# Will this change to a Trainium2 kernel pass its check?

The kernel runs 3 model parts in a row (wan, longf, mobilellm) on the 8 cores of one Trainium2 chip. It is written with Tile and Bass and kept as a source tree under src/, which a build step joins into one file. The check builds it, runs it in the instruction-level simulator with the race detector on, and compares the outputs with a reference. The source before the change passes.

## The change

~~~diff
--- a/src/common/exchange.py
+++ b/src/common/exchange.py
@@ -78,6 +78,17 @@
                 engine.wait_ge(t.line.sent, t.leave)
             engine.clobber_nop([engine.lower_ap(s if _is_ap(s) else s[:]) for s in srcs])
             engine.nop().then_inc(gone, 1)
+    def clear(self, tiles):
+        cleared = self.local("cleared")
+        with self.tc.tile_critical(done={(cleared, 1): tiles}):
+            for t in tiles:
+                last = self.nc.gpsimd.memset(t[:], 0.0)
+            last.then_inc(cleared, 1)
+            self.nc.gpsimd.wait_ge(cleared, 1)
+    def hello(self, arena):
+        dst, src = arena.next("hello"), arena.next("hello")
+        self.nc.gpsimd.memset(src[:], 0.0)
+        return self.swap("hello", dst, src)
     def swap(self, name, dst, src, line=None):
         return self.post(name, lambda r: [Send(r ^ 1, dst[:], src[:])], [dst], [src], line=line)
     def pair_lines(self, n):
--- a/src/longf/qkv.py
+++ b/src/longf/qkv.py
@@ -4,10 +4,8 @@
 from src.longf.config import KT, OWN, SCALE, T, TILE
 RING = (0, 1, 2, 3)
 def halo_buffers(ctx):
-    a, nc = ctx.arena, ctx.nc
-    ctx.l_k_in, ctx.l_v_in = ([a.next(n) for _ in range(2)] for n in ("l_k_in", "l_v_in"))
-    for t in (*ctx.l_k_in, *ctx.l_v_in):
-        nc.gpsimd.memset(t[:], 0.0)
+    ctx.l_k_in, ctx.l_v_in = ([ctx.arena.next(n) for _ in range(2)] for n in ("l_k_in", "l_v_in"))
+    ctx.net.clear([*ctx.l_k_in, *ctx.l_v_in])
 def _halo(ctx, name, own, dst):
     def table(r):
         g, s = divmod(r, 2)
--- a/src/mobilellm/layer.py
+++ b/src/mobilellm/layer.py
@@ -12,8 +12,7 @@
     yield
 def clear_first(ctx):
     ctx.m_kv_in = [ctx.arena.next("m_kv_in") for _ in range(3)]
-    for t in ctx.m_kv_in:
-        ctx.nc.gpsimd.memset(t[:], 0.0)
+    ctx.net.clear(ctx.m_kv_in)
 def clear_shares(ctx):
     ctx.nc.gpsimd.memset(ctx.arena["m_both"][:], 0.0)
 def send_third(ctx, c):
--- a/src/schedule.py
+++ b/src/schedule.py
@@ -20,6 +20,7 @@
 from src.wan import layer as wan
 from src.wan import output as wan_output
 from src.wan import plan as wan_plan
+from src.wan import start as wan_start
 def run(tc, ins, outs, sbuf, psum):
     nc = tc.nc
     stages = wan_plan.STAGES + longf_plan.STAGES + mobilellm_plan.STAGES
@@ -28,6 +29,7 @@
     ctx.net, ctx.tables = Net(tc), Tables(nc)
     holds = [nc.dram_tensor(f"y{i}_hold", shape, BF16) for i, shape in enumerate(([1024, 1536], [640, 768]))]
     with tc.manual_schedule():
+        wan_start.tokens(ctx)
         ctx.rank = nc.partition_id()
         ctx.stream = Stream(tc, arena, wan_plan.loads(ins, ctx.rank) + longf_plan.loads(ins) + mobilellm_plan.loads(ins), "w_up.4")
         ctx.consts = consts.Consts(ctx)
--- a/src/wan/layer.py
+++ b/src/wan/layer.py
@@ -2,31 +2,24 @@
 from src.wan import attention, cross, ffn, ln1, mod, proj, reduce, source, start
 from src.wan.config import HEADS, T
 from src.wan.proj import TURN
-def begin(ctx, clear_first, fetch_more):
-    a = ctx.arena
+def begin(ctx):
     start.inputs(ctx)
     mod.activate(ctx)
-    clear_first(ctx)
-    ctx.stream.ahead(3)
+    ctx.stream.ahead(2)
+    ctx.net.hello(ctx.arena)
     start.vectors(ctx)
-    ctx.stream.ahead(4)
-    start.source_vectors(ctx)
-    start.memory_rows(ctx)
-    ctx.stream.ahead(3)
-    start.more_vectors(ctx)
-    fetch_more()
     ctx.consts.cast()
     mod.condition(ctx)
-    res = [a.next("x0h") for _ in range(2)]
     for t in range(2):
         ln1.stats(ctx, t)
-    ln1.normalize(ctx, 0)
-    drain(mod.own_part(ctx, ["w_mod_a"]))
-    ln1.normalize(ctx, 1)
+    norm, own = [ln1.normalize(ctx, t) for t in range(2)], mod.own_part(ctx, ["w_mod_a"])
+    play((norm[0], 1), (norm[1], 1), (own, None))
+    ctx.stream.hold(ctx.net, ctx.mod_sent[2])
+    ctx.stream.ahead(3)
+    play((norm[0], None), (norm[1], None))
     start.products(ctx)
     drain(mod.land(ctx, 0, ctx.nc.tensor))
     ln1.modulate(ctx)
-    return res
 def after_keys(ctx, res):
     start.rotary(ctx)
     yield
@@ -35,7 +28,7 @@
         yield
     start.source_products(ctx)
     yield
-def keys(ctx):
+def keys(ctx, fetch_more):
     a, nc, vec = ctx.arena, ctx.nc, ctx.vecs["early"]
     sq, sums = a.next("sq"), []
     def done(j, xg):
@@ -45,6 +38,13 @@
     yield from proj.heads(ctx, "w_k", lambda k: a["hT"][:, :, k, :], lambda i: vec.col("g_kn", i), lambda i: a["bg"][:, 6 + i:7 + i],
                           lambda i: vec.col("b_k", i), sq, done)
     t = proj.post_key_sums(ctx, "kstat", sq, "kstat", "kstat_in")
+    ctx.stream.hold(ctx.net, t)
+    ctx.stream.ahead(2)
+    start.memory_rows(ctx)
+    start.source_vectors(ctx)
+    ctx.stream.ahead(3)
+    start.more_vectors(ctx)
+    fetch_more()
     yield
     rk = a.next("rk")
     proj.key_scale(ctx, "kstat", t, "kstat", "kstat_in", rk)
@@ -53,10 +53,11 @@
         nc.vector.tensor_mul(a["k_own"][:, 2 * j:2 * j + 2, :], sums[j][:], wide)
     ctx.k_sent = ctx.net.gather("k", *ctx.k_in, a["k_own"])
     yield
-def values(ctx):
+def values(ctx, clear_first):
     a = ctx.arena
     yield from proj.values(ctx, "w_v", lambda t, k: a["hT"][:, t, k, :], a["v_own"])
     ctx.v_sent = ctx.net.gather("v", *ctx.v_in, a["v_own"])
+    clear_first(ctx)
     yield
 def queries(ctx):
     a, nc, vec = ctx.arena, ctx.nc, ctx.vecs["early"]
@@ -82,8 +83,9 @@
 def run(ctx, clear_first, fetch_more, prepare, half_done):
     a, net, nc = ctx.arena, ctx.net, ctx.nc
     ctx.k_in, ctx.v_in, ctx.sums = [a.next("k_in") for _ in range(3)], [a.next("v_in") for _ in range(3)], {}
-    res = begin(ctx, clear_first, fetch_more)
-    k, v, small = keys(ctx), values(ctx), after_keys(ctx, res)
+    res = [a.next("x0h") for _ in range(2)]
+    begin(ctx)
+    k, v, small = keys(ctx, fetch_more), values(ctx, clear_first), after_keys(ctx, res)
     play((k, 1), (small, 1), (k, HEADS + 1), (small, 1), (v, 2), (k, None), (v, None), (small, 1), (queries(ctx), None), (small, None))
     ctx.stream.hold(net, ctx.arrivals[-1])
     drain(mod.own_part(ctx, ["w_mod_b.0", "w_mod_b.1"]), source_positions(ctx))
--- a/src/wan/ln1.py
+++ b/src/wan/ln1.py
@@ -5,15 +5,17 @@
 from src.wan.mod import mod
 RING = (4, 5, 6, 7)
 def stats(ctx, t):
-    row_stats(ctx, ctx.arena["mv"][:, t, :], ctx.arena["bn"][:, t], ctx.arena["x_rows"][:, t, :], EPS)
+    row_stats(ctx, ctx.arena["mv"][:, t, :], ctx.arena["bn"][:, t], ctx.arena[f"x_rows{t}"][:], EPS)
 def normalize(ctx, t):
     nc, a = ctx.nc, ctx.arena
-    x, n, mv, nT = a["x_rows"], a["n_rows"], a["mv"], a["nT"]
-    nc.vector.tensor_scalar(n[:, t, :], x[:, t, :], mv[:, t, 0:1], mv[:, t, 1:2], op0=ALU.subtract, op1=ALU.mult)
-    rows_to_cols(ctx, RING, n[:, t], KT, lambda k0, m, ps: nc.vector.tensor_copy(nT[:, t, k0:k0 + m, :], ps[:, :, :]), 6)
+    x, n, mv, nT = a[f"x_rows{t}"], a["n_rows"], a["mv"], a["nT"]
+    nc.vector.tensor_scalar(n[:, t, :], x[:], mv[:, t, 0:1], mv[:, t, 1:2], op0=ALU.subtract, op1=ALU.mult)
+    yield
+    rows_to_cols(ctx, RING, n[:, t], KT, lambda k0, m, ps: (nc.scalar.copy if k0 else nc.vector.tensor_copy)(nT[:, t, k0:k0 + m, :], ps[:, :, :]), 6)
+    yield
 def residual(ctx, t, half_res):
     nc = ctx.nc
-    rows_to_cols(ctx, RING, ctx.arena["x_rows"][:, t], KT, lambda k0, m, ps: nc.scalar.mul(half_res[:, k0:k0 + m, :], ps[:, :, :], 0.5), 6)
+    rows_to_cols(ctx, RING, ctx.arena[f"x_rows{t}"], KT, lambda k0, m, ps: nc.scalar.mul(half_res[:, k0:k0 + m, :], ps[:, :, :], 0.5), 6)
 def modulate(ctx):
     nc, a = ctx.nc, ctx.arena
     nT, h, plus = a["nT"], a["hT"], a["mod_plus"]
--- a/src/wan/plan.py
+++ b/src/wan/plan.py
@@ -16,7 +16,7 @@
         Buf("mod_own", (128, 6), F32, s, "w_att", copies=2), Buf("mod_rows", (6, 128), F32, s, "w_att", copies=2),
         Buf("mods_rows", (48, 128), F32, s, "w_att", copies=2), Buf("mods", (128, 72), F32, s, "w_down"),
         Buf("mod_plus", (128, 2, KT), F32, s, "w_up"), Buf("mod_bias", (128, 3, KT), F32, s, "w_down"),
-        Buf("x_rows", (128, 2, 1536), BF16, s, "w_q"), Buf("n_rows", (128, 2, 1536), BF16, s, "w_mod"),
+        *(Buf(f"x_rows{t}", (128, 1536), BF16, s, "w_q") for t in range(2)), Buf("hello", (1, 8), F32, s, "m_out", copies=2), Buf("n_rows", (128, 2, 1536), BF16, s, "w_mod"),
         Buf("bn", (128, 2, 3, 6), F32, s, s), Buf("mv", (128, 2, 2), F32, s, s),
         Buf("nT", (128, 2, KT, 128), BF16, s, "w_mod"),
         Buf("mem_rows", (128, 2, 1536), BF16, s, "w_mem"), Buf("memT", (128, KT, MEM), BF16, "w_q", "w_mem"),
--- a/src/wan/start.py
+++ b/src/wan/start.py
@@ -3,11 +3,13 @@
 from src.common.vectors import Vectors
 from src.wan.config import KT
 RING = (4, 5, 6, 7)
+def tokens(ctx):
+    for t in range(2):
+        x = ctx.arena[f"x_rows{t}"]
+        fetch(ctx, ctx.nc.sync, f"x{t}", [(x[:], ctx.ins["wan_x"][128 * t:128 * t + 128, :])], [x])
 def inputs(ctx):
     nc, a, ins = ctx.nc, ctx.arena, ctx.ins
     fetch(ctx, nc.scalar, "cond", [(a["cond_rows"][:], ins["wan_cond"].rearrange("o (t p) -> (o t) p", p=128))], [a["cond_rows"]])
-    x = a["x_rows"]
-    fetch(ctx, nc.scalar, "x", [(x[:, t, :], ins["wan_x"][128 * t:128 * t + 128, :]) for t in range(2)], [x])
     ctx.vecs["b_mod"] = Vectors(ctx, "b_", [("b_mod", ins["wan_b_mod"])], nc.scalar)
 def vectors(ctx):
     ctx.vecs["early"] = Vectors(ctx, "e_", [(n, ctx.ins["wan_" + n]) for n in ("b_q", "b_k", "g_qn", "g_kn")], ctx.nc.scalar)
~~~

## Review

The change adds Net.clear and Net.hello, splits x_rows in two tiles, and moves fetches and clears to later points. The first question is how Net in src/common/exchange.py posts swaps, counts its semaphores and makes tiles wait on them.

~~~text
$ cat -n src/common/exchange.py | sed -n '1,80p'
1	from dataclasses import dataclass
2	from concourse.replica_groups import get_cc_xor_peer_info
3	N_ARMS = 128
4	RANKS = 8
5	@dataclass
6	class Send:
7	    to: int
8	    out: object
9	    src: object
10	    engines: int = 16
11	    def count(self, rank):
12	        return min(self.engines, 16 if (self.to ^ rank) < 4 else 8)
13	@dataclass
14	class Line:
15	    recv: object
16	    sent: object
17	    arrived: int = 0
18	    left: int = 0
19	@dataclass
20	class Transfer:
21	    line: Line
22	    arrive: int
23	    leave: int
24	    dsts: list
25	    srcs: list
26	def _mask(full, n):
27	    bits = [b for b in range(16) if full >> b & 1][:n]
28	    return sum(1 << b for b in bits)
29	class Net:
30	    def __init__(self, tc):
31	        self.tc, self.nc, self.open, self.shared = tc, tc.nc, {}, {}
32	        self.lines, self.turn, self.pairs = 0, 0, [[], []]
33	    def _peer(self, arm, rank, to, n):
34	        p = get_cc_xor_peer_info(arm.logical, rank ^ to, node_id_4=arm.node_id_4)
35	        return dict(pid=p.peer_pid, routing_id=p.peer_routing_id, dma_engine_mask=_mask(p.peer_dma_mask, n))
36	    def local(self, name):
37	        if name not in self.shared:
38	            self.shared[name] = self.tc.alloc_semaphore("net_" + name)
39	        return self.shared[name]
40	    def line(self, name):
41	        self.lines += 1
42	        return Line(*(self.tc.alloc_semaphore(f"{name}{self.lines}_{end}", fresh=True) for end in ("recv", "sent")))
43	    def post(self, name, table, dsts, srcs, after=None, line=None):
44	        nc = self.nc
45	        sends = {r: table(r) for r in range(RANKS)}
46	        arrive = {r: sum(s.count(q) for q in sends for s in sends[q] if s.to == r) for r in range(RANKS)}
47	        leave = {r: sum(s.count(r) for s in sends[r]) for r in range(RANKS)}
48	        line = line or self.line(name)
49	        all_in, all_out = max(arrive.values()), max(leave.values())
50	        line.arrived, line.left = line.arrived + all_in, line.left + all_out
51	        t = Transfer(line, line.arrived, line.left, dsts, srcs)
52	        posted = self.local("posted")
53	        with self.tc.tile_critical(done={(posted, 1): srcs + dsts}):
54	            if after is not None:
55	                nc.gpsimd.wait_ge(after.line.recv, after.arrive)
56	            for arm in nc.gpsimd.switch_core_id(n=N_ARMS):
57	                r = arm.logical % RANKS
58	                for s in sends[r]:
59	                    nc.gpsimd.remote_dma(s.out, s.src, remote_sem=line.recv, local_sem=line.sent, **self._peer(arm, r, s.to, s.count(r)))
60	                for sem, short in ((line.recv, all_in - arrive[r]), (line.sent, all_out - leave[r])):
61	                    if short:
62	                        nc.gpsimd.sem_inc(sem, short)
63	            nc.gpsimd.nop().then_inc(posted, 1)
64	        self.open[name] = t
65	        return t
66	    def land(self, t, engine):
67	        here = self.local(f"here_{engine.engine.name}")
68	        with self.tc.tile_critical(done={(here, 1): t.dsts}):
69	            engine.wait_ge(t.line.recv, t.arrive)
70	            engine.clobber_nop([engine.lower_ap(d if _is_ap(d) else d[:]) for d in t.dsts])
71	            engine.nop().then_inc(here, 1)
72	        t.dsts = []
73	    def retire(self, engine, *names):
74	        ts = [self.open.pop(name) for name in names]
75	        srcs, gone = [s for t in ts for s in t.srcs], self.local(f"gone_{engine.engine.name}")
76	        with self.tc.tile_critical(done={(gone, 1): srcs}):
77	            for t in ts:
78	                engine.wait_ge(t.line.sent, t.leave)
79	            engine.clobber_nop([engine.lower_ap(s if _is_ap(s) else s[:]) for s in srcs])
80	            engine.nop().then_inc(gone, 1)
~~~

Lines 43 to 80 show that post counts recv and sent per line, and that land and retire carry the waits for arrival and departure. This call asks in what order src/schedule.py runs the stages, and where it retires or lands transfers left open, such as hello would be, at the end of the kernel.

~~~text
$ cat -n src/schedule.py | sed -n '1,80p'
1	from src.common import consts
2	from src.common.arena import Arena, Banks
3	from src.common.context import Ctx
4	from src.common.exchange import Net
5	from src.common.order import chain
6	from src.common.rank0 import store
7	from src.common.stream import Stream, ring_bufs
8	from src.common.tables import Tables
9	from src.common.types import BF16
10	from src.longf import handover as longf_handover
11	from src.longf import layer as longf
12	from src.longf import output as longf_output
13	from src.longf import plan as longf_plan
14	from src.longf import qkv as longf_qkv
15	from src.longf import start as longf_start
16	from src.mobilellm import handover as mobilellm_handover
17	from src.mobilellm import layer as mobilellm
18	from src.mobilellm import plan as mobilellm_plan
19	from src.mobilellm import start as mobilellm_start
20	from src.wan import layer as wan
21	from src.wan import output as wan_output
22	from src.wan import plan as wan_plan
23	def run(tc, ins, outs, sbuf, psum):
24	    nc = tc.nc
25	    stages = wan_plan.STAGES + longf_plan.STAGES + mobilellm_plan.STAGES
26	    arena = Arena(sbuf, [*ring_bufs(stages, "w_cross"), *consts.bufs(stages), *wan_plan.bufs(), *longf_plan.bufs(stages[0]), *mobilellm_plan.bufs(stages[0])], stages)
27	    ctx = Ctx(nc, tc, ins, outs, arena, Banks(psum))
28	    ctx.net, ctx.tables = Net(tc), Tables(nc)
29	    holds = [nc.dram_tensor(f"y{i}_hold", shape, BF16) for i, shape in enumerate(([1024, 1536], [640, 768]))]
30	    with tc.manual_schedule():
31	        ctx.rank = nc.partition_id()
32	        ctx.stream = Stream(tc, arena, wan_plan.loads(ins, ctx.rank) + longf_plan.loads(ins) + mobilellm_plan.loads(ins), "w_up.4")
33	        ctx.consts = consts.Consts(ctx)
34	        handed = []
35	        rest = wan.run(ctx, lambda c: (longf_qkv.halo_buffers(c), mobilellm.clear_first(c)), lambda: (longf_start.fetches(ctx), mobilellm_start.fetches(ctx)),
36	                chain(longf.prepare(ctx), mobilellm.prepare(ctx)), lambda: handed.append(longf_handover.send(ctx)))
37	        mobilellm.clear_shares(ctx)
38	        longf.run(ctx, handed[0], chain(rest, wan_output.rows(ctx)), lambda: handed.append(mobilellm_handover.send_columns(ctx)))
39	        longf_output.rows(ctx)
40	        rows = mobilellm_handover.send_rows(ctx)
41	        h = mobilellm_handover.columns(ctx, handed[1])
42	        held = wan_output.send(ctx, holds[0]), longf_output.send(ctx, holds[1])
43	        def stores():
44	            ctx.stream.ahead(99)
45	            for i, t in enumerate(held):
46	                ctx.net.land(t, nc.sync)
47	                store(ctx, outs[i][:, :], holds[i][:, :])
48	        mobilellm.run(ctx, h, rows, stores)
49	        mobilellm.store_rows(ctx)
50	    ctx.net.retire(nc.sync, *list(ctx.net.open))
~~~

src/schedule.py line 50 retires open transfers on nc.sync by their sent counts. This call asks what stages and buffers src/wan/plan.py gives, and in what order its loads stand.

~~~text
$ cat -n src/wan/plan.py | sed -n '1,80p'
1	from concourse import bass
2	from src.common.arena import Buf
3	from src.common.stream import Load, tall
4	from src.common.types import BF16, F32
5	from src.wan.config import FF_OWN, KT, MEM, T, UP_TILES
6	STAGES = ["w_start", "w_mod", "w_kv", "w_q", "w_mem", "w_att", "w_cross", "w_ln2", "w_up", "w_down", "w_out"]
7	def bufs():
8	    s = "w_start"
9	    return [
10	        Buf("cond_rows", (12, 128), BF16, s, s), Buf("condT", (128, 12), BF16, s, "w_att"),
11	        Buf("b_vrows", (72, 128), BF16, s, s), Buf("b_vcols", (128, 72), F32, s, "w_att"),
12	        Buf("e_vrows", (24, 128), BF16, s, "w_mod"), Buf("e_vcols", (128, 24), F32, s, "w_q"),
13	        Buf("w_vrows", (96, 128), BF16, s, "w_mem"), Buf("w_vcols", (128, 96), F32, s, "w_down"),
14	        Buf("s_vrows", (8, 128), BF16, s, "w_mem"), Buf("s_vcols", (128, 8), F32, s, "w_mem"),
15	        Buf("bg", (128, 12), F32, s, "w_q"), Buf("gg", (128, 2), F32, s, "w_mem"), Buf("bg_source", (128, 2), F32, s, "w_mem"),
16	        Buf("mod_own", (128, 6), F32, s, "w_att", copies=2), Buf("mod_rows", (6, 128), F32, s, "w_att", copies=2),
17	        Buf("mods_rows", (48, 128), F32, s, "w_att", copies=2), Buf("mods", (128, 72), F32, s, "w_down"),
18	        Buf("mod_plus", (128, 2, KT), F32, s, "w_up"), Buf("mod_bias", (128, 3, KT), F32, s, "w_down"),
19	        Buf("x_rows", (128, 2, 1536), BF16, s, "w_q"), Buf("n_rows", (128, 2, 1536), BF16, s, "w_mod"),
20	        Buf("bn", (128, 2, 3, 6), F32, s, s), Buf("mv", (128, 2, 2), F32, s, s),
21	        Buf("nT", (128, 2, KT, 128), BF16, s, "w_mod"),
22	        Buf("mem_rows", (128, 2, 1536), BF16, s, "w_mem"), Buf("memT", (128, KT, MEM), BF16, "w_q", "w_mem"),
23	        Buf("ck_part", (128, 2, MEM), BF16, "w_mem", "w_att"), Buf("cv_part", (128, 2, 192), BF16, "w_mem", "w_att"),
24	        Buf("ck_sq", (128, 2, MEM), BF16, "w_mem", "w_mem"), Buf("ck_sum", (1, MEM), F32, "w_mem", "w_att"), Buf("ck_sums", (8, MEM), F32, s, "w_att"),
25	        Buf("x0h", (128, KT, 128), BF16, s, "w_cross", copies=2), Buf("x2h", (128, 2, KT, 128), BF16, "w_up", "l_in"),
26	        Buf("hT", (128, 2, KT, 128), BF16, "w_mod", "w_q"),
27	        Buf("cs_rows", (128, 2, 2, 64), BF16, s, "w_kv"), Buf("cs_twice", (128, 2, 2, 128), BF16, s, "w_kv"),
28	        Buf("cosT", (128, T), F32, s, "w_q"), Buf("sinT", (128, T), F32, s, "w_q"),
29	        Buf("xg", (128, 2, T), BF16, "w_kv", "w_q", copies=3), Buf("sq", (128, 6, T), BF16, "w_kv", "w_q"),
30	        Buf("t1", (128, 2, T), F32, "w_kv", "w_q", copies=2), Buf("t3", (128, 2, T), F32, "w_kv", "w_kv", copies=3),
31	        Buf("kstat", (128, T), F32, "w_kv", "w_q"), Buf("kstat_in", (128, T), F32, s, "w_kv"),
32	        Buf("rk", (128, T), F32, "w_kv", "w_att", copies=2),
33	        Buf("qstat", (128, 2), F32, s, "w_down"), Buf("qstat_in", (128, 2), F32, s, "w_down"), Buf("rq", (128, 2), F32, s, "w_down"),
34	        Buf("ck", (128, 6, MEM), BF16, s, "w_ln2"), Buf("cv", (128, 2, 768), BF16, s, "w_ln2"),
35	        Buf("k_own", (128, 6, T), BF16, "w_kv", "w_att"), Buf("k_in", (128, 6, T), BF16, s, "w_att", copies=3),
36	        Buf("v_own", (128, 2, 768), BF16, "w_kv", "w_att"), Buf("v_in", (128, 2, 768), BF16, s, "w_att", copies=3),
37	        Buf("qT", (128, 6, T), BF16, "w_q", "w_att"),
38	        Buf("p", (128, 1024), BF16, "w_att", "w_ln2", copies=3),
39	        Buf("pT", (128, 8, 128), BF16, "w_att", "w_ln2", copies=2),
40	        Buf("st", (128, 8), F32, s, "w_down", copies=6),
41	        Buf("mixT", (128, 6, 128), BF16, "w_att", "w_up", copies=2),
42	        Buf("x1", (128, KT, 128), BF16, "w_att", "w_ln2", copies=2), Buf("x2", (128, KT, 128), BF16, "w_cross", "w_up", copies=2),
43	        Buf("part", (128, 4, 128), BF16, "w_att", "l_qkv", copies=6),
44	        Buf("in_o", (128, 4, 128), BF16, "w_q", "w_cross", copies=6),
45	        Buf("in_co", (128, 4, 128), BF16, "w_att", "w_up", copies=6),
46	        Buf("in_down", (128, 4, 128), BF16, "w_ln2", "l_qkv", copies=6),
47	        Buf("cqT", (128, 6, 128), BF16, "w_att", "w_ln2", copies=2), Buf("csq", (128, 6, 128), BF16, "w_att", "w_cross", copies=1),
48	        Buf("cstat", (128, 1), F32, s, "w_down", copies=2), Buf("cstat_in", (128, 1), F32, s, "w_down", copies=2),
49	        Buf("rc", (128, 1), F32, s, "w_down", copies=2),
50	        Buf("mean", (128, 128), F32, "w_ln2", "w_up", copies=2), Buf("rstd", (128, 128), F32, "w_ln2", "w_up", copies=2),
51	        Buf("sq2", (128, KT, 128), BF16, "w_ln2", "w_up"),
52	        Buf("h2T", (128, KT, 128), BF16, "w_ln2", "w_up", copies=2),
53	        Buf("hid", (128, UP_TILES, T), BF16, "w_up", "w_down"),
54	        Buf("x3T", (128, KT, T), BF16, "w_down", "l_qkv"), Buf("x3b", (128, 8, 6, 32), BF16, "w_down", "l_att"),
55	        Buf("y_rows", (128, 2, 1536), BF16, "w_out", "m_out"),
56	    ]
57	def loads(ins, rank):
58	    out = [Load("w_mod_a", ((0, 128, (12, 384)), None, tall(ins["wan_w_mod"], bass.ds(rank * 384, 384))))]
59	    def tall12(w, c, n=384):
60	        out.append(Load(f"{w}.{c}", ((0, 128, (12, n)), None, tall(ins["wan_" + w], slice(384 * c, 384 * c + n)))))
61	    for w in ("w_k", "w_v", "w_q"):
62	        for c in range(2):
63	            tall12(w, c)
64	    for c in range(2):
65	        at = bass.ds(rank * 768 + 3072 + 384 * c, 384)
66	        out.append(Load(f"w_mod_b.{c}", ((0, 128, (12, 384)), None, tall(ins["wan_w_mod"], at))))
67	    out.append(Load("w_ckv", ((0, 128, (12, 192)), None, tall(ins["wan_w_ck"], slice(0, 192))),
68	                    ((12 * 192, 128, (12, 192)), None, tall(ins["wan_w_cv"], slice(0, 192)))))
69	    for w in ("w_o", "w_cq", "w_co"):
70	        for c in range(2):
71	            if w == "w_cq":
72	                tall12(w, c)
73	            else:
74	                out.append(Load(f"{w}.{c}", ((0, 128, (6, 768)), None, tall(ins["wan_" + w], slice(768 * c, 768 * c + 768)))))
75	    for c in range(6):
76	        tall12("w_up", c, min(384, FF_OWN - 384 * c))
77	    down = ins["wan_w_down"]
78	    for c in range(6):
79	        cols = slice(256 * c, 256 * c + 256)
80	        out.append(Load(f"w_down.{c}", ((0, 128, (17, 256)), None, tall(down[0:17 * 128, :], cols)),
~~~

This call asks how Stream.ahead and Stream.hold in src/common/stream.py order the weight loads and which ring slots they wait on.

~~~text
$ cat -n src/common/stream.py | sed -n '1,80p'
1	from src.common.arena import Buf
2	from src.common.types import BF16
3	SLOT = 4608
4	SLOTS, MORE = 10, 3
5	def ring_bufs(stages, more_from):
6	    return [Buf("ring", (128, SLOT), BF16, stages[0], stages[-1], copies=SLOTS), Buf("ring_more", (128, SLOT), BF16, more_from, stages[-1], copies=MORE)]
7	class Load:
8	    def __init__(self, name, *parts):
9	        self.name, self.parts = name, parts
10	    def issue(self, tc, slot, sem):
11	        with tc.tile_critical(done={(sem, 16 * len(self.parts)): [slot]}):
12	            for where, cols, src in self.parts:
13	                dst = view(slot, *where)
14	                tc.nc.sync.dma_start(out=dst if cols is None else dst[:, :, cols], in_=src).then_inc(sem, 16)
15	class Stream:
16	    def __init__(self, tc, arena, loads, grow_at):
17	        self.tc, self.arena, self.loads = tc, arena, list(loads)
18	        self.issued, self.slots = 0, {}
19	        self.sems = [tc.alloc_semaphore(f"ring{i}") for i in range(SLOTS + MORE)]
20	        self.order, turn = [], 0
21	        names = [load.name for load in self.loads]
22	        for n in range(len(names)):
23	            at = n - names.index(grow_at)
24	            joined = at >= 0 and at % (SLOTS + MORE) < MORE
25	            self.order.append(SLOTS + at % (SLOTS + MORE) if joined else turn % SLOTS)
26	            turn += not joined
27	    def ahead(self, n=1):
28	        for _ in range(min(n, len(self.loads) - self.issued)):
29	            load, place = self.loads[self.issued], self.order[self.issued]
30	            slot = self.arena.next("ring" if place < SLOTS else "ring_more")
31	            load.issue(self.tc, slot, self.sems[place])
32	            self.issued += 1
33	            self.slots[load.name] = slot
34	    def hold(self, net, t):
35	        here = net.local("held")
36	        with self.tc.tile_critical(done={(here, 1): []}):
37	            self.tc.nc.sync.wait_ge(t.line.recv, t.arrive)
38	            self.tc.nc.sync.nop().then_inc(here, 1)
39	    def get(self, name, off=0, parts=128, shape=None):
40	        while name not in self.slots:
41	            self.ahead()
42	        return view(self.slots[name], off, parts, shape)
43	def view(slot, off, parts, shape):
44	    n = 1
45	    for d in shape:
46	        n *= d
47	    assert off + n <= SLOT, (off, shape)
48	    flat = slot[0:parts, off:off + n]
49	    return flat if len(shape) == 1 else flat.rearrange("p (a b) -> p a b", a=shape[0])
50	def tall(src, cols):
51	    return src.rearrange("(k p) n -> p k n", p=128)[:, :, cols]
~~~

This call asks in which order src/wan/layer.py issues begin, keys, values, and the later holds and aheads before the change.

~~~text
$ cat -n src/wan/layer.py | sed -n '1,80p'
1	from src.common.order import drain, play
2	from src.wan import attention, cross, ffn, ln1, mod, proj, reduce, source, start
3	from src.wan.config import HEADS, T
4	from src.wan.proj import TURN
5	def begin(ctx, clear_first, fetch_more):
6	    a = ctx.arena
7	    start.inputs(ctx)
8	    mod.activate(ctx)
9	    clear_first(ctx)
10	    ctx.stream.ahead(3)
11	    start.vectors(ctx)
12	    ctx.stream.ahead(4)
13	    start.source_vectors(ctx)
14	    start.memory_rows(ctx)
15	    ctx.stream.ahead(3)
16	    start.more_vectors(ctx)
17	    fetch_more()
18	    ctx.consts.cast()
19	    mod.condition(ctx)
20	    res = [a.next("x0h") for _ in range(2)]
21	    for t in range(2):
22	        ln1.stats(ctx, t)
23	    ln1.normalize(ctx, 0)
24	    drain(mod.own_part(ctx, ["w_mod_a"]))
25	    ln1.normalize(ctx, 1)
26	    start.products(ctx)
27	    drain(mod.land(ctx, 0, ctx.nc.tensor))
28	    ln1.modulate(ctx)
29	    return res
30	def after_keys(ctx, res):
31	    start.rotary(ctx)
32	    yield
33	    for t in range(2):
34	        ln1.residual(ctx, t, res[t])
35	        yield
36	    start.source_products(ctx)
37	    yield
38	def keys(ctx):
39	    a, nc, vec = ctx.arena, ctx.nc, ctx.vecs["early"]
40	    sq, sums = a.next("sq"), []
41	    def done(j, xg):
42	        t3 = a.next("t3")
43	        proj.rope(ctx, xg, lambda t1, t2: nc.vector.tensor_add(t3[:], t1[:], t2[:]))
44	        sums.append(t3)
45	    yield from proj.heads(ctx, "w_k", lambda k: a["hT"][:, :, k, :], lambda i: vec.col("g_kn", i), lambda i: a["bg"][:, 6 + i:7 + i],
46	                          lambda i: vec.col("b_k", i), sq, done)
47	    t = proj.post_key_sums(ctx, "kstat", sq, "kstat", "kstat_in")
48	    yield
49	    rk = a.next("rk")
50	    proj.key_scale(ctx, "kstat", t, "kstat", "kstat_in", rk)
51	    wide = rk[:].unsqueeze(1).broadcast_to([128, 2, T])
52	    for j in range(3):
53	        nc.vector.tensor_mul(a["k_own"][:, 2 * j:2 * j + 2, :], sums[j][:], wide)
54	    ctx.k_sent = ctx.net.gather("k", *ctx.k_in, a["k_own"])
55	    yield
56	def values(ctx):
57	    a = ctx.arena
58	    yield from proj.values(ctx, "w_v", lambda t, k: a["hT"][:, t, k, :], a["v_own"])
59	    ctx.v_sent = ctx.net.gather("v", *ctx.v_in, a["v_own"])
60	    yield
61	def queries(ctx):
62	    a, nc, vec = ctx.arena, ctx.nc, ctx.vecs["early"]
63	    sq = a.next("sq")
64	    def done(j, xg):
65	        proj.rope(ctx, xg, lambda t1, t2: nc.vector.tensor_add(a["qT"][:, 2 * j:2 * j + 2, :], t1[:], t2[:]))
66	    yield from proj.heads(ctx, "w_q", lambda k: a["hT"][:, :, k, :], lambda i: vec.col("g_qn", i), lambda i: a["bg"][:, i:i + 1],
67	                          lambda i: vec.col("b_q", i), sq, done)
68	    ctx.q_sums = proj.row_sums(ctx, TURN, "q", sq, a["qstat"], a["qstat_in"], [slice(0, 128), slice(128, 256)])
69	    ctx.arrivals = [*ctx.net.forward(ctx.k_sent), *ctx.net.forward(ctx.v_sent)]
70	    yield
71	def source_positions(ctx):
72	    yield from start.memory(ctx)
73	    yield from source.project(ctx)
74	    ctx.source_sent = source.send(ctx)
75	def before_out(ctx):
76	    yield from mod.land(ctx, 24, ctx.nc.tensor)
77	    mod.biases(ctx)
78	    yield
79	    yield from source.finish(ctx, ctx.source_sent)
80	    ctx.net.retire(ctx.nc.vector, "source")
~~~

The lines gave loads on nc.sync in tile_critical, holds on nc.sync before later loads, and the former order in layer.py. Hazards: the repeated wait on cleared; clears against peers' writes; holds blocking nc.sync; PSUM ring turns; hello's unwaited receipt. Where is tile_critical defined in lib/concourse?

~~~text
$ grep -rnE 'tile_critical|fresh|def alloc_semaphore|sem_clear|range_clear|clear_sem' lib/concourse
(library or docs, not printed)
~~~

The search pointed to lib/concourse/tile_rust.pyi, lines 734 and 849, for alloc_semaphore and tile_critical. This call asks where src/ names the tiles, transfers and fetches that the change touches, including mod_sent, x_rows, m_kv_in, l_k_in, l_v_in and ctx.net calls.

~~~text
$ grep -rnE 'mod_sent|x_rows|m_kv_in|l_[kv]_in|net\.(land|retire|post|swap|pair_lines)\(|def fetch' src
src/wan/proj.py:39:    return ctx.net.swap(name, a[stat_in], a[stat])
src/wan/proj.py:42:    ctx.net.land(t, nc.vector)
src/wan/proj.py:44:    ctx.net.retire(nc.vector, name)
src/wan/proj.py:52:    return ctx.net.swap(name, stat_in, stat)
src/wan/proj.py:55:    ctx.net.land(t, nc.vector)
src/wan/proj.py:57:    ctx.net.retire(nc.vector, name)
src/wan/cross.py:35:    ctx.sums[t] = ctx.net.swap(f"cq{t}", stat_in, stat)
src/wan/output.py:19:    return ctx.net.post("y0", table, [hold[:, :]], [src])
src/wan/layer.py:80:    ctx.net.retire(ctx.nc.vector, "source")
src/wan/layer.py:94:        net.land(t, nc.tensor)
src/wan/layer.py:103:        net.land(t, nc.tensor)
src/wan/layer.py:106:    net.retire(nc.tensor, "k_near", "k_far", "k_hop", "v_near", "v_far", "v_hop")
src/wan/start.py:9:    x = a["x_rows"]
src/wan/source.py:40:    return ctx.net.post("source", table, [ck, cv, sums], [a["ck_part"], a["cv_part"], a["ck_sum"]])
src/wan/source.py:43:    ctx.net.land(sent, nc.vector)
src/wan/plan.py:19:        Buf("x_rows", (128, 2, 1536), BF16, s, "w_q"), Buf("n_rows", (128, 2, 1536), BF16, s, "w_mod"),
src/wan/mod.py:33:    ctx.mod_sent = n, dst, ctx.net.post(f"mod{n}", lambda r: [Send(q, dst[n * r:n * r + n, :], rows[0:n], 8) for q in range(RANKS)], [dst], [rows])
src/wan/mod.py:36:    nc, a, (n, rows, t) = ctx.nc, ctx.arena, ctx.mod_sent
src/wan/mod.py:37:    ctx.net.land(t, engine)
src/wan/mod.py:44:    ctx.net.retire(nc.vector, f"mod{n}")
src/wan/ln1.py:8:    row_stats(ctx, ctx.arena["mv"][:, t, :], ctx.arena["bn"][:, t], ctx.arena["x_rows"][:, t, :], EPS)
src/wan/ln1.py:11:    x, n, mv, nT = a["x_rows"], a["n_rows"], a["mv"], a["nT"]
src/wan/ln1.py:16:    rows_to_cols(ctx, RING, ctx.arena["x_rows"][:, t], KT, lambda k0, m, ps: nc.scalar.mul(half_res[:, k0:k0 + m, :], ps[:, :, :], 0.5), 6)
src/mobilellm/handover.py:15:    return ctx.net.post("m_in", table, [dst], [blocks])
src/mobilellm/handover.py:19:    ctx.net.land(sent, nc.scalar)
src/mobilellm/handover.py:44:    return ctx.net.post("m_rows", table, [dst], [src])
src/mobilellm/layer.py:14:    ctx.m_kv_in = [ctx.arena.next("m_kv_in") for _ in range(3)]
src/mobilellm/layer.py:15:    for t in ctx.m_kv_in:
src/mobilellm/layer.py:26:    ctx.m_rows_sent.append(ctx.net.post(f"y2{c}", table, [hold], [y]))
src/mobilellm/layer.py:32:    ctx.m_share_sent = ctx.net.post("y2share", table, [both], [share])
src/mobilellm/layer.py:35:    ctx.net.land(ctx.m_share_sent, nc.vector)
src/mobilellm/layer.py:38:        ctx.net.land(t, ctx.nc.sync)
src/mobilellm/layer.py:45:    net.land(ctx.m_sent, nc.tensor)
src/mobilellm/layer.py:46:    net.retire(nc.tensor, "m_in", "m_rows")
src/mobilellm/layer.py:47:    drain(attention.attend(ctx, [a["m_kv"], *ctx.m_kv_in]))
src/mobilellm/layer.py:48:    net.retire(nc.tensor, "m_kv")
src/mobilellm/layer.py:49:    net.land(rows_sent, nc.vector)
src/mobilellm/start.py:7:def fetches(ctx):
src/mobilellm/plan.py:18:        Buf("m_kv", (128, KV_WIDTH), BF16, "w_up", "m_att"), Buf("m_kv_in", (128, KV_WIDTH), BF16, start, "m_att", copies=3),
src/mobilellm/qkv.py:45:        return [Send(2 * to + s, ctx.m_kv_in[(to ^ g) - 1][:], kv[:]) for to in (3, 2, 1) if to > g]
(66 lines in all)
~~~

m_kv_in is written from src/mobilellm/qkv.py line 45. This call asks what own_part and land in src/wan/mod.py send, over which lines and PSUM rings, and what the third entry of mod_sent would be.

~~~text
$ cat -n src/wan/mod.py | sed -n '1,80p'
1	from src.common.matmul import accumulate
2	from src.common.tables import SILU
3	from src.common.types import ACT, ALU, BF16, F32
4	from src.common.exchange import RANKS, Send
5	from src.wan.config import KT
6	RING = (4, 5, 6, 7)
7	def condition(ctx):
8	    nc, a = ctx.nc, ctx.arena
9	    ps = ctx.banks.take(RING, (128, 12), BF16)
10	    nc.tensor.transpose(ps[:], a["cond_rows"][:], ctx.consts.ident[:12, :12])
11	    nc.vector.tensor_copy(a["condT"][:], ps[:])
12	    ctx.vecs["b_mod"].turn(RING)
13	def activate(ctx):
14	    rows = ctx.arena["cond_rows"]
15	    ctx.tables.use(SILU)
16	    ctx.nc.scalar.activation(rows[:], rows[:], ACT.Silu)
17	def own_part(ctx, slots):
18	    nc, a, n = ctx.nc, ctx.arena, 3 * len(slots)
19	    cond, ps, own, rows = a["condT"], ctx.banks.take((0,), (128, n), F32), a.next("mod_own"), a.next("mod_rows")
20	    for c, slot in enumerate(slots):
21	        w = ctx.stream.get(slot, shape=(12, 384))
22	        for j in range(3):
23	            accumulate(nc, ps[:, 3 * c + j:3 * c + j + 1],
24	                       [(w[:, k, 128 * j:128 * j + 128], cond[:, k:k + 1]) for k in range(KT)])
25	    yield
26	    nc.vector.tensor_copy(own[:, 0:n], ps[:])
27	    yield
28	    ps = ctx.banks.take((0,), (n, 128), F32)
29	    nc.tensor.transpose(ps[:], own[:, 0:n], ctx.consts.exact[:])
30	    yield
31	    nc.vector.tensor_copy(rows[0:n], ps[:])
32	    dst = a.next("mods_rows")
33	    ctx.mod_sent = n, dst, ctx.net.post(f"mod{n}", lambda r: [Send(q, dst[n * r:n * r + n, :], rows[0:n], 8) for q in range(RANKS)], [dst], [rows])
34	    yield
35	def land(ctx, at, engine):
36	    nc, a, (n, rows, t) = ctx.nc, ctx.arena, ctx.mod_sent
37	    ctx.net.land(t, engine)
38	    ps = ctx.banks.take((0,), (128, RANKS * n), F32)
39	    nc.tensor.transpose(ps[:], rows[0:RANKS * n], ctx.consts.exact[:RANKS * n, :RANKS * n])
40	    yield
41	    nc.vector.tensor_add(a["mods"][:, at:at + RANKS * n], ps[:], ctx.vecs["b_mod"].col("b_mod", at, RANKS * n))
42	    i = 0 if at == 0 else 1
43	    nc.vector.tensor_scalar(a["mod_plus"][:, i, :], mod(ctx, 3 * i + 1, 0, KT), 1.0, None, op0=ALU.add)
44	    ctx.net.retire(nc.vector, f"mod{n}")
45	    yield
46	def biases(ctx):
47	    nc, a, vec = ctx.nc, ctx.arena, ctx.vecs["wan"]
48	    for i, (k, b) in enumerate(((2, "b_o"), (5, "b_down"))):
49	        nc.vector.scalar_tensor_tensor(a["mod_bias"][:, i, :], mod(ctx, k, 0, KT), 0.5, vec.col(b, 0, KT), op0=ALU.mult, op1=ALU.mult)
50	    nc.vector.tensor_scalar(a["mod_bias"][:, 2, :], vec.col("b_co", 0, KT), 0.5, None, op0=ALU.mult)
51	def mod(ctx, i, k=0, n=1):
52	    a = 12 * i + k
53	    return ctx.arena["mods"][:, a:a + n]
~~~

own_part stores the transfer third in mod_sent. This call asks which pages of docs/ speak of tile_critical semaphores, their resetting between bodies, and waits inside the body.

~~~text
$ grep -rnE 'tile_critical|memset.*order|in order|out of order' docs
(library or docs, not printed)
~~~

This call asks who writes l_k_in and l_v_in in src/longf/qkv.py, and from which peers, as against the moved clears.

~~~text
$ cat -n src/longf/qkv.py | sed -n '1,60p'
1	from src.common.exchange import Send
2	from src.common.matmul import accumulate
3	from src.common.types import ACT, ALU, F32
4	from src.longf.config import KT, OWN, SCALE, T, TILE
5	RING = (0, 1, 2, 3)
6	def halo_buffers(ctx):
7	    a, nc = ctx.arena, ctx.nc
8	    ctx.l_k_in, ctx.l_v_in = ([a.next(n) for _ in range(2)] for n in ("l_k_in", "l_v_in"))
9	    for t in (*ctx.l_k_in, *ctx.l_v_in):
10	        nc.gpsimd.memset(t[:], 0.0)
11	def _halo(ctx, name, own, dst):
12	    def table(r):
13	        g, s = divmod(r, 2)
14	        return ([Send(2 * g + 2 + s, dst[0][:], own[:], 8)] if g < 3 else []) + ([Send(2 * g - 2 + s, dst[1][:], own[:], 8)] if g else [])
15	    return ctx.net.post(name, table, list(dst), [own])
16	def project(ctx):
17	    nc, a, vec = ctx.nc, ctx.arena, ctx.vecs["longf"]
18	    x, q, k, v = a["l_x"], a["l_q"], a["l_k"], a["l_v"]
19	    wq, wk = (ctx.stream.get("l_qk", off, shape=(6, 384)) for off in (0, 2304))
20	    wv = ctx.stream.get("l_vo", shape=(6, 384))
21	    def columns(w):
22	        ps = ctx.banks.take(RING, (128, 3, T), F32)
23	        for i in range(3):
24	            accumulate(nc, ps[:, i, :], [(w[:, c, 128 * i:128 * i + 128], x[:, c, :]) for c in range(KT)])
25	        return ps
26	    ps = columns(wk)
27	    yield
28	    rows = [ctx.banks.take(RING, (TILE, OWN), F32) for _ in range(2)]
29	    for t in range(2):
30	        accumulate(nc, rows[t][:], [(x[:, c, TILE * t:TILE * t + TILE], wv[:, c, :]) for c in range(KT)])
31	    for i in range(3):
32	        nc.scalar.activation(k[:, i, :], ps[:, i, :], ACT.Identity, bias=vec.col("b_k", i))
33	    ctx.halo_k = _halo(ctx, "l_k", k, ctx.l_k_in)
34	    yield
35	    ps = columns(wq)
36	    for t in range(2):
37	        nc.scalar.copy(v[:, t, :], rows[t][:])
38	    ctx.halo_v = _halo(ctx, "l_v", v, ctx.l_v_in)
39	    yield
40	    for b in range(2):
41	        half = slice(64 * b, 64 * b + 64)
42	        for i in range(3):
43	            nc.vector.tensor_scalar(q[half, 2 * i + b, :], ps[half, i, :], vec.col("b_q", i)[half], SCALE, op0=ALU.add, op1=ALU.mult)
44	    yield
~~~

The halo posts in src/longf/qkv.py write l_k_in and l_v_in two ranks away. The search in docs/ pointed to docs/trainium-docs/programming-models/02-tile.md, lines 86 and 118 to 140. This call asks how done counts work across bodies and which accesses each entry covers.

~~~text
$ cat -n docs/trainium-docs/programming-models/02-tile.md | sed -n '78,157p'
(library or docs, not printed)
~~~

Line 147 and line 157 of 02-tile.md say that values count from a body's entry, which closes the repeated wait on cleared. The earlier search named tile_rust.pyi line 734. What does alloc_semaphore ask of a fresh semaphore that nobody waits for, such as hello's recv?

~~~text
$ cat -n lib/concourse/tile_rust.pyi | sed -n '730,775p'
(library or docs, not printed)
~~~

Lines 734 to 747 of tile_rust.pyi say that closing the context clears even fresh semaphores. The change shows no land for hello, and line 50 of src/schedule.py waits for sent counts. Does the check report the clear of hello's recv against the peer's increments?

## Verdict

1. The change adds hello, moves the clears behind the v gather, splits x_rows, and puts holds between weight loads.
2. Holds: mod.py line 33 stores the transfer third in mod_sent. w_mod_a is issued before the first hold and w_k.1 right after it. No cycle is seen.
3. cleared: values count from the body's entry (02-tile.md lines 147, 157), so its second wait is sound. One increment stands for several memsets; the detector's view was not read.
4. Moved clears: Pool waits for them before the later w_mod_b exchange, which goes to all ranks and is landed in before_out. The halo and m_kv writes likely follow it.
5. PSUM: normalize uses banks 4 to 7, own_part bank 0.
6. Weightiest: post increments the peer's recv. The returned transfer of hello is dropped and no land is added; schedule.py line 50 retires through sent, while land waits for recv. Closing the context clears recv (tile_rust.pyi lines 734 to 747), so no wait that was read orders the peer's increments before this clear. This likely gives a semaphore race.

Forecast: semaphore race.

## The check

~~~text
tile_stack_wan_longf_mobilellm.py: 49 modules, 1960 lines
E   concourse.bass_interp.WorkerRaceCondition: Worker process crashed during simulation: 2 (exit code 1), 3 (exit code 1), 7 (exit code 1), 8 (exit code 1)
E   Worker 2 raised bass_rust.SemaphoreRace: Pool (I-33682) clears semaphore 119:hello1_recv from 16 to 0 but is not ordered after these increments of it, which may then land after it:
E     core 0 (I-179) (incremented it to 16)
E   (The other workers' errors are in this exception's `raised`, and on stderr.)
1 failed
~~~

## Finding the cause

The answer is yes: on worker 2, Pool clears hello1_recv from 16 to 0 without an order after core 0's increments. Line 52 of src/schedule.py waits for departures, while land in src/common/exchange.py waits for recv. Does one land of hello on nc.sync before the last retire cure it?

The message names hello1_recv, the receive semaphore of the swap posted by Net.hello: core 0 raises it to 16 on core 1, and core 1's Pool clears it to 0 with no order between the two. In src/common/exchange.py, post takes a fresh line for the swap; land holds the wait on recv, while retire waits on sent. src/wan/layer.py drops the transfer that hello returns, and the change gives it no land. Line 52 of src/schedule.py retires hello through the sent count, which tells of this core's own send and not of the peer's. The clear at the close of the context can therefore come before the peer's sixteen increments. The call ctx.net.hello(ctx.arena) in begin set it off.

~~~diff
--- a/src/schedule.py
+++ b/src/schedule.py
@@ -49,5 +49,6 @@
                 store(ctx, outs[i][:, :], holds[i][:, :])
         mobilellm.run(ctx, h, rows, stores)
         mobilellm.store_rows(ctx)
+    ctx.net.land(ctx.net.open["hello"], nc.sync)
     ctx.net.retire(nc.sync, *list(ctx.net.open))
 
~~~

The kernel likely passes: nc.sync waits for 16 on hello1_recv before the context closes, so the clear follows the peer's increments. The wait stands at the end of the kernel. A further fault hidden behind the first crash remains possible.

~~~text
tile_stack_wan_longf_mobilellm.py: 49 modules, 1961 lines
Relative error of output 0 in the simulator: 4.532e-03
Relative error of output 1 in the simulator: 6.809e-03
Relative error of output 2 in the simulator: 7.194e-03
1 passed
~~~

## Why

Net.hello in src/common/exchange.py posts a swap whose peer raises hello1_recv, and begin in src/wan/layer.py drops the returned transfer. The changed kernel had no land for hello; the retire that ends src/schedule.py waits on nc.sync for hello's sent semaphore, which concerns the core's own send. The check raised a SemaphoreRace on worker 2: Pool clears hello1_recv from 16 to 0 without being ordered after core 0's increments. With one added line, which lands hello on nc.sync before that retire and so waits for hello1_recv, the check passed.

To carry away: in src/common/exchange.py retire waits on a transfer's sent semaphore and land on its recv semaphore; in these runs hello failed with the retire alone and held with a land before it.

Read before the verdict: src/common/exchange.py:1-80, src/schedule.py:1-80, src/wan/plan.py:1-80, src/common/stream.py:1-80, src/wan/layer.py:1-80, src/wan/mod.py:1-80, src/longf/qkv.py:1-60, docs/trainium-docs/programming-models/02-tile.md:78-157, lib/concourse/tile_rust.pyi:730-775.
